# Will this change to a Trainium2 kernel pass its check?

The kernel runs 3 model parts in a row (eva02, sana, gemma270) on the 8 cores of one Trainium2 chip. It is written with Tile and Bass and kept as a source tree under src/, which a build step joins into one file. The check builds it, runs it in the instruction-level simulator with the race detector on, and compares the outputs with a reference. The source before the change passes.

## The change

~~~diff
--- a/src/eva02/layer.py
+++ b/src/eva02/layer.py
@@ -72,7 +72,7 @@
     rope.combine(m, L, "k", 1, 4, act)
     norm_in.turn_weight_parts(m, L, "v", 7, act)
     m.preload("Exp")
-def rest(m, L, cols, rows, with_half, beside_norm):
+def rest(m, L, cols, rows, with_half, beside_norm, at_end):
     clear_old(m, L)
     marks = project.project(m, L)
     project.moments(m, L, marks)
@@ -84,14 +84,16 @@
     L.zh_at, L.zhT_at = {}, {}
     hidden.normalize(m, L, 1)
     ffn.begin_down(m, rows, 2)
-    beside_norm()
+    back = beside_norm()
     warm.keep(m, 6, 3, L.half_at[1])
     hidden.turned(m, L, 1, cols, (4, 5, 6), (m.act, m.dve, m.act))
+    back()
     hidden.normalize(m, L, 0)
     own_turned = lambda half: half == 0 and hidden.turned(m, L, 0, cols, (7, 4, 5), (m.act, m.dve, m.act))
     marks = ffn.down(m, L, 1, 0, own_turned)
     part_at = pair.send_sums(m, "part", L.part_peer, L.part, C.SPANS, marks, 0)
     m.stream.hold("s_q0", part_at)
     marks = ffn.down(m, L, 0, 2)
+    at_end()
     L.y_at = pair.finish(m, L.x1, L.part_peer, part_at, L.y, C.SPANS, marks, 2, with_half)
 
--- a/src/eva02/project.py
+++ b/src/eva02/project.py
@@ -10,7 +10,6 @@
         a, b = half * 512, half * 512 + 512
         dense.begin(m, half, 512, rows.row("eva02_b_o", a, b), (0, m.const["eye"], L.own[:, a:b]))
     beside()
-    warm.keep(m, 6, 6)
 def project(m, L):
     marks = []
     views = [m.stream.use(f"e_o{i}") for i in range(3)]
--- a/src/gemma270/cache.py
+++ b/src/gemma270/cache.py
@@ -1,11 +1,13 @@
 from src.common import turn
 from src.gemma270 import config as C
 GROUPS = [(b, t, min(t + 4, C.TILES)) for b in range(C.SEQS) for t in range(0, C.TILES, 4)]
-def turn_keys(m, L, group, bank, lane):
+def turn_keys(m, L, group, bank):
     b, t0, t1 = GROUPS[group]
     sources = [L.k[:, b, t, f, :] for t in range(t0, t1) for f in range(2)]
     done = turn.blocks(m, bank, sources, [L.kv_at["k", b]])
     src = m.psum.half_words(bank, len(sources) * 128)
     dst = L.k[:, b, t0:t1, :, :].rearrange("p t f e -> p (t f e)")
-    L.keys_at = getattr(L, "keys_at", []) + [turn.out_plain(m, lane, dst, src, bank, done)]
+    def back(lane):
+        L.keys_at = getattr(L, "keys_at", []) + [turn.out_plain(m, lane, dst, src, bank, done)]
+    return back
 
--- a/src/sana/layer.py
+++ b/src/sana/layer.py
@@ -1,26 +1,31 @@
 from src.common import pair, warm
 from src.sana import config as C, ffn, mix, norm_in, project, qkv
-def to_norm(m, L, cols, rows, beside_norm, beside_state):
+def to_shares(m, L, cols, rows, beside_norm):
     L.m1.close(C.EPS)
-    qkv.begin(m, rows)
+    qkv.begin(m, rows, ("k", 2), ("v", 0))
     beside_norm()
-    warm.keep(m, 7, 2, L.m1.joined)
+    warm.keep(m, 3, 4)
     norm_in.turned(m, L, cols)
     m.dve.mark(m.nc.vector.memset(L.part, 0.0))
     qkv.keys(m, L, rows)
     qkv.values(m, L, rows)
     qkv.state(m, L)
-    got = mix.trade(m, L)
-    mix.total(m, L, got)
+    L.shares_at = mix.trade(m, L)
+def from_shares(m, L, cols, rows, beside_state, beside_norm):
+    mix.total(m, L, L.shares_at)
     qkv.queries(m, L, cols)
     beside_state()
-    warm.keep(m, 7, 6)
     project.begin(m, L, rows, 0, 1)
     mix.shares(m, L, lambda: project.begin(m, L, rows, 2))
     ffn.clear_old(m, L)
     project.project(m, L)
-def from_norm(m, L, cols, rows):
+    back = beside_norm()
+    warm.keep(m, 1, 3)
+    project.close(m, L)
+    warm.keep(m, 1, 2, L.m2.joined)
     project.turned(m, L, cols)
+    back()
+    m.stream.hold("s_down1", L.peer_at)
     ffn.up(m, L, cols)
     part_at = pair.send_sums(m, "s_part", L.part_peer, L.sent, C.SPANS, ffn.down(m, L, rows, 1, 4), 4)
     L.y_at = pair.finish(m, L.x1, L.part_peer, part_at, L.y, C.SPANS, ffn.down(m, L, rows, 0, 0), 0)
--- a/src/sana/project.py
+++ b/src/sana/project.py
@@ -1,5 +1,5 @@
 from concourse import mybir
-from src.common import dense, turn, warm
+from src.common import dense, turn
 from src.common.norm import Moments
 from src.sana import config as C
 OP = mybir.AluOpType
@@ -20,9 +20,8 @@
         m.act.wait(L.m2.piece(c, m.psum.bank(bank, C.CHUNK), done))
         L.x1_at.append(m.act.mark(m.nc.scalar.copy(L.x1[:, a:b], m.psum.bank(bank, C.CHUNK))))
         m.bank_free(L.x1_at[-1], bank)
-    warm.keep(m, 1, 4)
+def close(m, L):
     L.m2.close(C.EPS)
-    warm.keep(m, 1, 2, L.m2.joined)
 def turned(m, L, cols):
     m.act.wait(cols.ready)
     m.dve.wait(cols.ready, *L.x1_at)
--- a/src/sana/qkv.py
+++ b/src/sana/qkv.py
@@ -7,8 +7,8 @@
 OPEN = [("k", 0), ("k", 1), ("k", 2), ("v", 0)]
 def term(rows, n, c):
     return rows.row(f"sana_b_{n}", c * C.CHUNK, (c + 1) * C.CHUNK)
-def begin(m, rows):
-    for n, c in OPEN:
+def begin(m, rows, *which):
+    for n, c in which:
         dense.begin(m, BANKS[n] + c, C.CHUNK, term(rows, n, c))
 def chunk(m, L, rows, n, c):
     w = m.stream.use(f"s_{n}{c}")
--- a/src/schedule.py
+++ b/src/schedule.py
@@ -1,5 +1,5 @@
 from concourse import mybir
-from src.common import consts, order
+from src.common import consts, order, warm
 from src.common.arena import Shelf
 from src.common.exchange import Exchange
 from src.common.machine import Machine
@@ -8,7 +8,7 @@
 from src.eva02.plan import Plan as EvaPlan, loads as eva_loads
 from src.gemma270 import cache, layer as gemma, tables as gemma_tables
 from src.gemma270.plan import Plan as GemmaPlan, cols as gemma_cols, load_cache, loads as gemma_loads
-from src.sana import layer as sana, norm_in
+from src.sana import layer as sana, norm_in, qkv as sana_qkv
 from src.sana.plan import Plan as SanaPlan, loads as sana_loads
 EVA_COLS = [("eva02_g_m", 8), ("eva02_b_m", 8), ("eva02_g_hid", 11), ("eva02_b_hid", 11), ("eva02_b_q", 1), ("eva02_b_k", 1), ("eva02_b_v", 1)]
 SANA_COLS = [("sana_g_a", 9), ("sana_b_a", 9), ("sana_g_m", 9), ("sana_b_m", 9), ("sana_b_q", 9), ("sana_b_mup", 12)]
@@ -59,35 +59,39 @@
         load_cache(m, G, "k", E.early_free)
         load_cache(m, G, "v", [], [0])
         m.sp.wait(hello)
-        turn_keys = lambda groups, banks, lane=m.act: [cache.turn_keys(m, G, n, bank, lane) for n, bank in zip(groups, banks)]
-        project.trade(m, E, rows, lambda: turn_keys((0, 1, 2, 3), (2, 3, 4, 5), m.dve))
+        def turn_keys(groups, banks, *lanes):
+            back = [cache.turn_keys(m, G, n, bank) for n, bank in zip(groups, banks)]
+            return lambda: [write(lane) for write, lane in zip(back, lanes)]
+        project.trade(m, E, rows, lambda: turn_keys((0, 1), (2, 3), m.dve, m.act)())
+        scols.turn(4)
+        gcols.turn(5)
         m.sp.wait(E.recv_at)
         m.stream.issue(upto="e_down3")
-        scols.turn(3)
-        gcols.turn(4)
-        eva02.rest(m, E, cols, rows, lambda half, mark: norm_in.moments(m, S, half, mark), lambda: turn_keys([4], [7]))
+        with_half = lambda half, mark: norm_in.moments(m, S, half, mark)
+        at_end = lambda: (sana_qkv.begin(m, rows, ("k", 0), ("k", 1)), warm.keep(m, 6, 3))
+        eva02.rest(m, E, cols, rows, with_half, lambda: turn_keys([2], [7], m.act), at_end)
         load_cache(m, G, "v", [E.own_free], [1])
         m.stream.issue(upto="s_up0")
-    with m.section("sana"):
+    with m.section("sana_shares"):
         m.preload("Gelu_apprx_tanh")
         there = []
         def beside_norm():
             there.append(m.exchange.to_first("y0", y0_all, E.y, E.y_at))
-            turn_keys((5, 6), (6, 7))
-        def beside_state():
-            turn_keys((7, 8, 9), (4, 5, 3), m.dve)
-            gemma_tables.build(m, G, gcols)
-        sana.to_norm(m, S, scols, rows, beside_norm, beside_state)
-        m.stream.issue()
+            turn_keys((3, 4), (6, 7), m.act, m.act)()
+        sana.to_shares(m, S, scols, rows, beside_norm)
     with tc.manual_schedule(engines={mybir.EngineType.SP}):
-        last_sections(m, E, S, G, scols, rows, outs, there, y0_all, y1_all)
-def last_sections(m, E, S, G, scols, rows, outs, there, y0_all, y1_all):
+        last_sections(m, E, S, G, scols, gcols, rows, turn_keys, outs, there, y0_all, y1_all)
+def last_sections(m, E, S, G, scols, gcols, rows, turn_keys, outs, there, y0_all, y1_all):
     nc, wait = m.nc, m.exchange
     with m.section("y0_there"):
         wait.await_at_first(there[0], y0_all)
+        wait.pass_after(wait.sent["shares"], y0_all)
     store(nc, m.pid, outs[0], y0_all, E.y)
-    with m.section("sana_ffn"):
-        sana.from_norm(m, S, scols, rows)
+    with m.section("sana_state"):
+        beside_state = lambda: gemma_tables.build(m, G, gcols)
+        sana.from_shares(m, S, scols, rows, beside_state, lambda: turn_keys([5], [7], m.act))
+        m.stream.issue()
+        turn_keys((6, 7, 8, 9), (3, 7, 4, 5), m.act, m.dve, m.act, m.dve)()
     with m.section("gemma270_scores"):
         m.preload("Exp")
         there.append(wait.to_first("y1", y1_all, S.y, S.y_at))
~~~

## Review

The change splits sana's first half at the shares trade, moves key turns and renames sections. Does src/common/exchange.py define pass_after and the sent dictionary that the change uses, and which semaphores do the trades increment and wait on?

~~~text
$ cat -n src/common/exchange.py | sed -n '1,73p'
1	from concourse.replica_groups import get_cc_xor_peer_info, get_hbm_peer
2	from src.common.arena import FP32, WIDTH
3	ARMS, CORES = 128, 8
4	ENGINES = 8
5	def route_to_first(logical):
6	    peer = get_cc_xor_peer_info(logical, logical % CORES)
7	    mask, kept = peer.peer_dma_mask, 0
8	    for bit in range(16):
9	        if mask >> bit & 1 and kept.bit_count() < ENGINES:
10	            kept |= 1 << bit
11	    assert kept.bit_count() == ENGINES
12	    return peer.peer_pid, peer.peer_routing_id, kept
13	class Exchange:
14	    PAIR_ENGINES = 16
15	    def __init__(self, m):
16	        self.m = m
17	        self.at = 0
18	        self.sent = {}
19	    def box(self, name, shape, dtype):
20	        n = WIDTH[dtype]
21	        for d in shape[1:]:
22	            n *= d
23	        t = self.m.sbuf.place(name, shape, dtype, "mail", self.at)
24	        self.at += -(-n // 32) * 32
25	        return t
26	    def semaphores(self, name):
27	        return self.m.tc.alloc_semaphore(f"{name}_there"), self.m.tc.alloc_semaphore(f"{name}_here")
28	    def spread(self, name, out, in_, after, **pattern):
29	        m = self.m
30	        there, here = self.semaphores(name)
31	        m.pool.wait(*after)
32	        m.nc.gpsimd.remote_dma_broadcast_einops(out, in_, remote_sem=there, local_sem=here, **pattern)
33	        self.sent[name] = (here, m.nc.gpsimd.remote_dma_broadcast_local_sem_inc, None)
34	        return (there, 16, None)
35	    def hello(self, after):
36	        out = self.box("hello", [128, 8, 2], FP32)
37	        return self.spread("hello", out, self.m.const["zero"][:, 0:2], [after], repeat="R p c -> S p R c")
38	    def to_peer(self, name, out, in_, after):
39	        m, g = self.m, self.m.nc.gpsimd
40	        there, here = self.semaphores(name)
41	        m.pool.wait(*after)
42	        for arm in g.switch_core_id(n=ARMS):
43	            peer = get_hbm_peer(arm.pa)
44	            assert peer.peer_dma_mask.bit_count() == self.PAIR_ENGINES
45	            g.remote_dma(out, in_, there, here, peer.peer_pid, peer.peer_routing_id, peer.peer_dma_mask)
46	        self.sent[name] = (here, self.PAIR_ENGINES, None)
47	        return (there, self.PAIR_ENGINES, None)
48	    def to_first(self, name, whole, in_, after):
49	        m, g = self.m, self.m.nc.gpsimd
50	        there, here = self.semaphores(name)
51	        m.pool.wait(*after)
52	        for arm in g.switch_core_id(n=ARMS):
53	            rank = arm.logical % CORES
54	            if rank:
55	                g.remote_dma(whole[rank * 128 : (rank + 1) * 128, :], in_, there, here, *route_to_first(arm.logical))
56	            else:
57	                g.sem_inc(here, ENGINES)
58	        self.sent[name] = (here, ENGINES, None)
59	        m.named.append(whole)
60	        return there
61	    def await_at_first(self, there, whole):
62	        m, s = self.m, self.m.nc.sync
63	        total = (CORES - 1) * ENGINES
64	        s.wait_ge(there, (m.pid == 0) * total)
65	        s.clobber_nop([s.lower_ap(whole)])
66	        m.also[m.sp.mark(s.nop())] = [whole]
67	    def pass_after(self, mark, whole):
68	        m, s = self.m, self.m.nc.sync
69	        m.sp.wait(mark)
70	        s.keepalive_nop([s.lower_ap(whole)])
71	        m.also[m.sp.mark(s.nop())] = [whole]
72	    def settle(self, *arrivals):
73	        self.m.pool.wait(*self.sent.values(), *arrivals)
~~~

How do mark, wait, bank_free, section and preload of src/common/machine.py order instructions on each engine?

~~~text
$ cat -n src/common/machine.py | sed -n '1,77p'
1	from contextlib import contextmanager
2	from concourse import mybir
3	from src.common import arena
4	class Lane:
5	    def __init__(self, tc, engine, name):
6	        self.e = engine
7	        self.sem = tc.alloc_semaphore(f"{name}_count")
8	        self.n, self.seen, self.section = 0, {}, None
9	    def enter(self, section):
10	        self.n, self.section = 0, section
11	        self.seen = {k: v for k, v in self.seen.items() if k[1] is None}
12	    def mark(self, inst):
13	        inst.then_inc(self.sem, 1)
14	        self.n += 1
15	        return (self.sem, self.n, self.section)
16	    @property
17	    def so_far(self):
18	        return (self.sem, self.n, self.section)
19	    def wait(self, *marks):
20	        for m in marks:
21	            if isinstance(m, list):
22	                self.wait(*m)
23	            elif m is not None and m[2] in (None, self.section):
24	                sem, value, section = m
25	                key = (id(sem), section)
26	                if self.seen.get(key, 0) < value:
27	                    self.e.wait_ge(sem, value)
28	                    self.seen[key] = value
29	class Batch:
30	    def __init__(self, tc, name):
31	        self.sem = tc.alloc_semaphore(name)
32	        self.n = 0
33	    def add(self, lane, out, in_):
34	        lane.e.dma_start(out=out, in_=in_).then_inc(self.sem, 16)
35	        self.n += 16
36	    @property
37	    def all(self):
38	        return (self.sem, self.n, None)
39	class Machine:
40	    def __init__(self, tc, ins):
41	        nc = tc.nc
42	        self.tc, self.nc, self.ins = tc, nc, ins
43	        self.pe = Lane(tc, nc.tensor, "pe")
44	        self.act = Lane(tc, nc.scalar, "act")
45	        self.dve = Lane(tc, nc.vector, "dve")
46	        self.pool = Lane(tc, nc.gpsimd, "pool")
47	        self.sp = Lane(tc, nc.sync, "sp")
48	        self.lanes = (self.pe, self.act, self.dve, self.pool, self.sp)
49	        self.sbuf = arena.Sbuf(nc)
50	        self.psum = arena.Psum(nc)
51	        self.const = {}
52	        self.stream = None
53	        self.exchange = None
54	    @contextmanager
55	    def section(self, name):
56	        done = {}
57	        for lane in self.lanes:
58	            lane.enter(name)
59	        self.psum.free = [None] * 8
60	        before = {i.name for i in self.nc.all_instructions()}
61	        with self.tc.tile_critical(name=name, done=done):
62	            self.also, self.named = {}, []
63	            yield self
64	            body = [i for i in self.nc.all_instructions() if i.name not in before]
65	            mine = [*self.sbuf.touched(body), self.psum.t[:], *self.named]
66	            for lane in self.lanes[:4]:
67	                if lane.n:
68	                    done[(lane.sem, lane.n)] = mine
69	            for (sem, value, _), tensors in self.also.items():
70	                done[(sem, value)] = tensors
71	    def preload(self, function):
72	        self.nc.scalar.preload_act_table(getattr(mybir.ActivationFunctionType, function))
73	    def bank_wait(self, bank):
74	        self.pe.wait(self.psum.free[bank])
75	    def bank_free(self, mark, *banks):
76	        for b in banks:
77	            self.psum.free[b] = mark
~~~

The section code shows that Lane.wait at line 23 skips marks of other sections, and pass_after at lines 67 to 71 of exchange.py exists. The hazards to check are the shares mailbox across sections, the shares tile and banks across sections. What does src/sana/mix.py wait on in trade and total?

~~~text
$ cat -n src/sana/mix.py | sed -n '1,37p'
1	from concourse import mybir
2	from src.common import turn
3	from src.sana import config as C
4	OP = mybir.AluOpType
5	def trade(m, L):
6	    return m.exchange.spread("shares", L.shares, L.part, [L.part_at], rearrange="R p (S c) -> S p R c")
7	def total(m, L, got):
8	    m.dve.wait(got)
9	    with m.nc.allow_low_precision("the sum is fp32, the result is a matmul operand"):
10	        inst = m.nc.vector.tensor_reduce(L.total, L.shares.rearrange("p r c -> p c r"), mybir.AxisListType.X, OP.add)
11	    L.state_at = m.exchange.spread("state", L.state, L.total, [m.dve.mark(inst)], repeat="R p c -> S p (R c)")
12	    m.stream.hold("s_up1", L.state_at)
13	def shares(m, L, behind):
14	    v, t = m.nc.vector, m.nc.tensor
15	    m.pe.wait(L.state_at, L.qT_at)
16	    inst = [None] * 4
17	    for j in range(4):
18	        m.bank_wait(j)
19	    for g in range(C.GROUPS):
20	        for j in range(4):
21	            rows, at = slice(32 * j, 32 * j + 32), slice(g * C.WITH_SUM, (g + 1) * C.WITH_SUM)
22	            inst[j] = t.matmul(m.psum.bank(j)[:, at], L.qT[rows, g, :], L.state[rows, at], start=True, stop=True)
23	    done = [m.pe.mark(i) for i in inst]
24	    sums = m.psum.banks(0, 4)[:, :, 0 : C.STATE].rearrange("p j (g e) -> p j g e", e=C.WITH_SUM)
25	    m.dve.wait(*done)
26	    m.dve.wait(m.dve.mark(v.tensor_scalar(L.den, sums[:, :, :, C.HEAD], C.MIX_EPS, None, OP.add)))
27	    m.dve.wait(m.dve.mark(v.reciprocal(L.den, L.den)))
28	    out = L.mix.rearrange("p (g j e) -> p j g e", j=4, e=C.HEAD)
29	    L.mixT_at = []
30	    for bank, lane, a, b in ((4, m.act, 0, 4), (5, m.dve, 4, 9)):
31	        over = L.den[:, :, a:b].unsqueeze(3).to_broadcast([128, 4, b - a, C.HEAD])
32	        mark = m.dve.mark(v.tensor_tensor(out[:, :, a:b, :], sums[:, :, a:b, 0 : C.HEAD], over, OP.mult))
33	        turned = turn.blocks(m, bank, [L.mix[:, k * 128 : (k + 1) * 128] for k in range(a, b)], [mark])
34	        src = m.psum.half_words(bank, (b - a) * 128).rearrange("p (k t) -> p k t", t=128)
35	        L.mixT_at += [turn.out_plain(m, lane, L.mixT[:, a:b, :], src, bank, turned)] * (b - a)
36	    m.bank_free(mark, 0, 1, 2, 3)
37	    behind()
~~~

The section code shows banks start with no free mark at line 59, so each section trusts Tile for PSUM. Which banks and marks do begin, keys, values, state and queries of src/sana/qkv.py use, and is OPEN still read there?

~~~text
$ cat -n src/sana/qkv.py | sed -n '1,54p'
1	from concourse import mybir
2	from src.common import dense
3	from src.sana import config as C
4	ACT = mybir.ActivationFunctionType
5	OP = mybir.AluOpType
6	BANKS = {"k": 0, "v": 3}
7	OPEN = [("k", 0), ("k", 1), ("k", 2), ("v", 0)]
8	def term(rows, n, c):
9	    return rows.row(f"sana_b_{n}", c * C.CHUNK, (c + 1) * C.CHUNK)
10	def begin(m, rows):
11	    for n, c in OPEN:
12	        dense.begin(m, BANKS[n] + c, C.CHUNK, term(rows, n, c))
13	def chunk(m, L, rows, n, c):
14	    w = m.stream.use(f"s_{n}{c}")
15	    bias = None if (n, c) in OPEN else term(rows, n, c)
16	    done = dense.group(m, BANKS[n] + c, C.CHUNK, lambda k: L.hT[:, k, :], lambda k: w[:, k, :], range(C.KT), bias, lambda k: L.hT_at[k], first=bias is not None)
17	    m.stream.done(f"s_{n}{c}", done)
18	    return done
19	def keys(m, L, rows):
20	    for c in range(C.CHUNKS):
21	        m.act.wait(chunk(m, L, rows, "k", c))
22	        mark = m.act.mark(m.nc.scalar.activation(L.k[:, c * C.CHUNK : (c + 1) * C.CHUNK], m.psum.bank(c, C.CHUNK), ACT.Relu, bias=m.const["zero"][:, 0:1]))
23	        m.bank_free(mark, c)
24	    L.k_at = mark
25	def values(m, L, rows):
26	    m.dve.mark(m.nc.vector.memset(L.v[:, :, C.HEAD : C.WITH_SUM], 1.0))
27	    for c in range(C.CHUNKS):
28	        m.dve.wait(chunk(m, L, rows, "v", c))
29	        src = m.psum.bank(3 + c, C.CHUNK).rearrange("p (h e) -> p h e", e=C.HEAD)
30	        mark = m.dve.mark(m.nc.vector.tensor_copy(L.v[:, c * 12 : (c + 1) * 12, 0 : C.HEAD], src))
31	        m.bank_free(mark, 3 + c)
32	    L.v_at = mark
33	def state(m, L):
34	    m.pe.wait(L.k_at, L.v_at)
35	    m.bank_wait(6)
36	    for h in range(C.HEADS):
37	        g, j = divmod(h, 4)
38	        out = m.psum.bank(6)[32 * j : 32 * j + 32, g * C.WITH_SUM : (g + 1) * C.WITH_SUM]
39	        inst = m.nc.tensor.matmul(out, L.k[:, h * 32 : h * 32 + 32], L.v[:, h, :], start=True, stop=True)
40	    m.dve.wait(m.pe.mark(inst))
41	    L.part_at = m.dve.mark(m.nc.vector.tensor_copy(L.part[:, 0 : C.STATE], m.psum.bank(6, C.STATE)))
42	    m.bank_free(L.part_at, 6)
43	def queries(m, L, cols):
44	    L.qT_at = []
45	    for c in range(C.CHUNKS):
46	        w = m.stream.use(f"s_q{c}")
47	        done = dense.turned(m, c, lambda k, t: w[:, k, t * 128 : (t + 1) * 128], lambda k: L.hT[:, k, :], range(3), range(C.KT))
48	        m.stream.done(f"s_q{c}", done)
49	        m.act.wait(done, cols.ready)
50	        for t in range(3):
51	            src = m.psum.bank(c)[:, t * 128 : (t + 1) * 128]
52	            mark = m.act.mark(m.nc.scalar.activation(L.qT[:, c * 3 + t, :], src, ACT.Relu, bias=cols.col("sana_b_q", c * 3 + t), scale=1.0))
53	        m.bank_free(mark, c)
54	        L.qT_at.append(mark)
~~~

The changed turn_keys uses src/common/turn.py in two halves. Which bank waits does blocks take, and where does out_plain set the bank free?

~~~text
$ cat -n src/common/turn.py | sed -n '1,40p'
1	from concourse import mybir
2	OP = mybir.AluOpType
3	ACT = mybir.ActivationFunctionType
4	def blocks(m, bank, sources, after=()):
5	    m.pe.wait(m.const["eye_at"], *after)
6	    m.bank_wait(bank)
7	    out = m.psum.half_words(bank)
8	    for i, src in enumerate(sources):
9	        n = src.shape[1]
10	        inst = m.nc.tensor.transpose(out[0:n, i * 128 : i * 128 + src.shape[0]], src, m.const["eye"][0 : src.shape[0], 0 : src.shape[0]])
11	    return m.pe.mark(inst)
12	def out_scaled(m, lane, bank, pieces, after):
13	    lane.wait(after)
14	    marks = []
15	    for at, dst, scale, bias, *rows in pieces:
16	        src = m.psum.half_words(bank)[rows[0] if rows else slice(0, 128), at : at + dst.shape[1]]
17	        if lane is m.act:
18	            inst = m.nc.scalar.activation(dst, src, ACT.Identity, bias=bias, scale=scale)
19	        else:
20	            inst = m.nc.vector.tensor_scalar(dst, src, scale, bias, OP.mult, OP.add)
21	        marks.append(lane.mark(inst))
22	    m.bank_free(marks[-1], bank)
23	    return marks
24	def out_plain(m, lane, dst, src, bank, after):
25	    lane.wait(after)
26	    inst = m.nc.scalar.copy(dst, src) if lane is m.act else m.nc.vector.tensor_copy(dst, src)
27	    mark = lane.mark(inst)
28	    m.bank_free(mark, bank)
29	    return mark
30	def normalized(m, moments, x, z, out, pieces, scale, bias, again=()):
31	    marks, done = {}, []
32	    for ks, _, _ in pieces:
33	        cols = slice(ks[0] * 128, ks[-1] * 128 + 128)
34	        done.append(moments.rows(z[:, cols], x[:, cols]))
35	    for (ks, bank, lane), ready in zip(pieces, done):
36	        turned = blocks(m, bank, [z[:, k * 128 : (k + 1) * 128] for k in ks], [ready])
37	        places = [(i, k) for i, k in enumerate(ks)] + [(ks.index(b), k) for b, k in again if b in ks]
38	        got = out_scaled(m, lane, bank, [(i * 128, out[:, k, :], scale(k), bias(k)) for i, k in places], turned)
39	        marks |= {k: mark for (_, k), mark in zip(places, got)}
40	    return [marks[k] for k in sorted(marks)]
~~~

The change calls warm.keep on bank 6 with 3 at the end of eva02, on 3 with 4 in sana_shares, and on 1 in sana_state. What does src/common/warm.py write, and does it wait for the bank to be free?

~~~text
$ cat -n src/common/warm.py | sed -n '1,6p'
1	def keep(m, bank, count, *after):
2	    m.pe.wait(*after)
3	    m.bank_wait(bank)
4	    for _ in range(count):
5	        inst = m.nc.tensor.matmul(m.psum.bank(bank), m.const["hot"][:, 0, :], m.const["spare_row"], start=True, stop=True)
6	    m.bank_free(m.pe.mark(inst), bank)
~~~

The accumulations opened by dense.begin now start in the eva02 section for k chunks 0 and 1. Does src/common/dense.py wait for the bank at begin, and does group with first False continue the same bank?

~~~text
$ cat -n src/common/dense.py | sed -n '1,27p'
1	def group(m, bank, cols, lhs, rhs, tiles, bias=None, ready=lambda k: None, first=True, last=True):
2	    t = m.nc.tensor
3	    out = m.psum.bank(bank, cols)
4	    if first:
5	        m.bank_wait(bank)
6	    for i, k in enumerate(tiles):
7	        m.pe.wait(ready(k))
8	        inst = t.matmul(out, lhs(k), rhs(k), start=first and i == 0, stop=last and bias is None and i == len(tiles) - 1, skip_group_check=not first)
9	    if bias is not None:
10	        hot, row = bias
11	        inst = t.matmul(out, hot, row, start=False, stop=last)
12	    return m.pe.mark(inst)
13	def begin(m, bank, cols, *terms):
14	    m.bank_wait(bank)
15	    (hot, row), *others = terms
16	    m.nc.tensor.matmul(m.psum.bank(bank, cols), hot, row, start=True, stop=False, skip_group_check=True)
17	    for at, lhs, rhs in others:
18	        m.nc.tensor.matmul(m.psum.bank(bank)[:, at : at + rhs.shape[1]], lhs, rhs, start=False, stop=False, skip_group_check=True)
19	def turned(m, bank, lhs, rhs, tiles, ks, ready=lambda k: None):
20	    m.bank_wait(bank)
21	    for i, tile in enumerate(tiles):
22	        for j, k in enumerate(ks):
23	            m.pe.wait(ready(k))
24	            w = lhs(k, tile)
25	            out = m.psum.bank(bank)[0 : w.shape[1], i * 128 : (i + 1) * 128]
26	            inst = m.nc.tensor.matmul(out, w, rhs(k), start=j == 0, stop=j == len(ks) - 1)
27	    return m.pe.mark(inst)
~~~

The eva02 end now runs two begins before pair.finish. Which banks and marks do send_sums and finish of src/common/pair.py use, and what do they free?

~~~text
$ cat -n src/common/pair.py | sed -n '1,21p'
1	from concourse import mybir
2	OP = mybir.AluOpType
3	def send_sums(m, name, box, tile, spans, marks, base):
4	    sent = []
5	    for i, (a, b) in enumerate(spans):
6	        lane = (m.act, m.dve)[i % 2]
7	        lane.wait(marks[i])
8	        copy = m.nc.scalar.copy if lane is m.act else m.nc.vector.tensor_copy
9	        sent.append(lane.mark(copy(tile[:, a:b], m.psum.bank(base + i, b - a))))
10	        m.bank_free(sent[-1], base + i)
11	    return m.exchange.to_peer(name, box, tile, sent)
12	def finish(m, x, box, box_at, y, spans, marks, base, with_span=lambda i, mark: None):
13	    v, out = m.nc.vector, []
14	    m.dve.wait(box_at)
15	    m.dve.wait(m.dve.mark(v.tensor_tensor(x, x, box, OP.add)))
16	    for i, (a, b) in enumerate(spans):
17	        m.dve.wait(marks[i])
18	        out.append(m.dve.mark(v.tensor_tensor(y[:, a:b], m.psum.bank(base + i, b - a), x[:, a:b], OP.add)))
19	        m.bank_free(out[-1], base + i)
20	        with_span(i, out[-1])
21	    return out
~~~

The lines read show a hazard: v chunk 0 is opened in bank 3 (qkv.py lines 6 to 12), then warm.keep(m, 3, 4) restarts bank 3 with start=True. Other hazards to check are bank 7, the split shares and the double sp marks. What values do spare_row and hot of src/common/consts.py hold?

~~~text
$ cat -n src/common/consts.py | sed -n '1,39p'
1	import numpy as np
2	from concourse import mybir
3	from src.common.arena import BF16, FP32, Shelf
4	from src.common.machine import Batch
5	OP = mybir.AluOpType
6	def swap_matrix():
7	    p = np.zeros((128, 128), np.float32)
8	    for i in range(0, 128, 2):
9	        p[i + 1, i] = -1.0
10	        p[i, i + 1] = 1.0
11	    return p
12	def place(m, shelf):
13	    c = m.const
14	    c["raw"] = shelf.put("raw", [128, 256], FP32)
15	    c["eye32"] = c["raw"][:, 0:128]
16	    c["pair"] = shelf.put("pair", [128, 256], BF16)
17	    c["eye"], c["swap"] = c["pair"][:, 0:128], c["pair"][:, 128:256]
18	    for name, n, dtype in (("ones", 128, BF16), ("ones32", 128, FP32), ("zero", 8, FP32), ("minus_half", 16, FP32), ("spare", 8, FP32), ("eps_share", 1, FP32), ("eps", 1, FP32)):
19	        c[name] = shelf.put(name, [128, n], dtype)
20	    c["hot"] = shelf.put("hot", [128, 4, 128], BF16)
21	    c["spare_row"] = c["hot"].rearrange("p a b -> p (a b)")
22	def load(m, lane):
23	    table = m.nc.inline_tensor(np.concatenate([np.eye(128, dtype=np.float32), swap_matrix()], axis=1), name="eye_swap")
24	    batch = Batch(m.tc, "eye_load")
25	    batch.add(lane, m.const["raw"], table[:, :])
26	    m.preload("Sqrt")
27	    m.const["eye32_at"] = batch.all
28	def build(m):
29	    nc, c = m.nc, m.const
30	    for name, value in (("ones", 1.0), ("ones32", 1.0), ("zero", 0.0), ("minus_half", -0.5), ("eps_share", 256e-6 / 640), ("eps", 1e-6)):
31	        c["ones_at"] = m.pool.mark(nc.gpsimd.memset(c[name], value))
32	    m.pool.wait(c["ones_at"])
33	    m.pool.mark(nc.gpsimd.tensor_tensor(c["spare"][:, 0:1], c["ones32"][:, 0:1], c["minus_half"][:, 0:1], OP.pow))
34	    hot = c["hot"]
35	    m.dve.wait(m.dve.mark(nc.vector.memset(hot, 0.0)))
36	    for i in range(4):
37	        c["hot_at"] = m.dve.mark(nc.vector.memset(hot[32 * i : 32 * i + 1, i, :], 1.0))
38	    m.act.wait(c["eye32_at"])
39	    c["eye_at"] = m.act.mark(nc.scalar.copy(c["pair"], c["raw"]))
~~~

Lines 20 to 37 of consts.py give hot[0, 0, :] as 1 and spare_row as hot flattened, so keep leaves 1 in columns 0 to 127 of bank 3. Between the begin and the v matmuls of sana_shares stands norm_in.turned. Which banks does src/sana/norm_in.py use, and could one of them be an open bank from 0 to 3?

~~~text
$ cat -n src/sana/norm_in.py | sed -n '1,15p'
1	from src.common import turn
2	from src.common.norm import Moments
3	from src.sana import config as C
4	def moments(m, L, half, after):
5	    if half == 0:
6	        L.m1 = Moments(m, L.shelf, "s_m1", 3)
7	        L.m1.piece(2, L.y0[:, 0:128], after)
8	    L.m1.piece(half, L.y0[:, half * 512 : half * 512 + 512], after)
9	def turned(m, L, cols):
10	    m.act.wait(cols.ready)
11	    m.dve.wait(cols.ready)
12	    pieces = [((0, 1, 2, 3), 4, m.act), ((4, 5, 6, 7), 5, m.dve)]
13	    L.hT_at = turn.normalized(
14	        m, L.m1, L.y0, L.z, L.hT, pieces, lambda k: cols.col("sana_g_a", k), lambda k: cols.col("sana_b_a", k), [(0, 8)]
15	    )
~~~

norm_in uses banks 4 and 5. Bank 7 is claimed by the turn of group 2 and then by own_turned, which calls turned of src/eva02/hidden.py. Does turned of that file wait on the bank through blocks, so that back before it gives a usable free mark?

~~~text
$ cat -n src/eva02/hidden.py | sed -n '1,36p'
1	from concourse import mybir
2	from src.common import turn
3	from src.eva02 import config as C
4	OP = mybir.AluOpType
5	def join(m, L, g):
6	    v, dve = m.nc.vector, m.dve
7	    mine, theirs, t = L.half[:, g, :], L.half_peer[g], L.both[:, g, :]
8	    dve.wait(L.peer_half_at[1 - g])
9	    half = dve.mark(v.tensor_scalar(L.theirs[:, g, :], theirs, 0.5, None, OP.mult))
10	    dve.wait(L.half_at[g], half)
11	    a = dve.mark(v.tensor_scalar(t[:, 2:3], mine[:, 0:1], theirs[:, 0:1], None, OP.subtract))
12	    b = dve.mark(v.scalar_tensor_tensor(t[:, 0:2], mine, 0.5, L.theirs[:, g, :], OP.mult, OP.add))
13	    dve.wait(a, b)
14	    dve.wait(dve.mark(v.tensor_scalar(t[:, 2:3], t[:, 2:3], t[:, 2:3], 0.25, OP.mult, OP.mult)))
15	    out = L.hrstd[:, g : g + 1]
16	    summed = dve.mark(v.tensor_scalar(out, t[:, 1:2], t[:, 2:3], C.EPS, OP.add, OP.add))
17	    m.pool.wait(summed)
18	    return m.pool.mark(m.nc.gpsimd.tensor_tensor(out, out, m.const["minus_half"][:, 0:1], OP.pow))
19	def normalize(m, L, g):
20	    m.dve.wait(join(m, L, g))
21	    L.zh_at[g] = []
22	    for c in range(C.HID_CHUNKS):
23	        x = slice(c * C.CHUNK, (c + 1) * C.CHUNK)
24	        inst = m.nc.vector.tensor_scalar(L.zh[:, g, x], L.hid[:, g, x], L.both[:, g, 0:1], L.hrstd[:, g : g + 1], OP.subtract, OP.mult)
25	        L.zh_at[g].append(m.dve.mark(inst))
26	def turned(m, L, g, cols, banks, lanes):
27	    L.zhT_at[g] = [None] * C.HID_KT
28	    spans = [(k * 128, k * 128 + 128) for k in range(C.HID_KT - 1)] + [(C.HID - 128, C.HID)]
29	    for ks, bank, lane in zip((range(0, 3), range(3, 7), range(7, 11)), banks, lanes):
30	        done = turn.blocks(m, bank, [L.zh[:, g, a:b] for a, b in spans[ks[0] : ks[-1] + 1]], [L.zh_at[g][(spans[ks[-1]][1] - 1) // C.CHUNK]])
31	        pieces = []
32	        for j, k in enumerate(ks):
33	            rows = slice(C.OLD if k == C.HID_KT - 1 else 0, 128)
34	            pieces.append((j * 128, L.zhT[rows, g, k, :], cols.col("eva02_g_hid", k)[rows, :], cols.col("eva02_b_hid", k)[rows, :], rows))
35	        for k, mark in zip(ks, turn.out_scaled(m, lane, bank, pieces, done)):
36	            L.zhT_at[g][k] = mark
~~~

CHUNK decides how much of bank 3 belongs to v chunk 0. Which values do CHUNK, CHUNKS and HEAD have in src/sana/config.py?

~~~text
$ grep -rnE . src/sana/config.py
1:D, HID, HEADS, HEAD = 1152, 2880 // 2, 36, 32
2:EPS, MIX_EPS = 1e-5, 1e-6
3:KT = D // 128
4:CHUNK = 384
5:CHUNKS = D // CHUNK
6:SPANS = tuple((c * CHUNK, (c + 1) * CHUNK) for c in range(CHUNKS))
7:UP = [(a, min(a + CHUNK, HID)) for a in range(0, HID, CHUNK)]
8:HID_KT = -(-HID // 128)
9:OLD = 128 * HID_KT - HID
10:WITH_SUM = HEAD + 1
11:GROUPS = HEADS // 4
12:STATE = GROUPS * WITH_SUM
13:SHARE = -(-STATE // 8)
14:Y_WIDTH = 1024
~~~

config.py gives CHUNK 384. hidden.py waits on bank 7 through blocks. Tolerance and bias values were not shown. Does the clobbered bank 3 decide the outcome?

## Verdict

1. The change opens v chunk 0 in sana_shares through qkv.begin(("k", 2), ("v", 0)). BANKS in sana/qkv.py line 6 puts it in bank 3, where dense.begin writes the bias with start=True, stop=False.
2. The old filler was warm.keep(m, 7, 2, joined), in bank 7. The new one is warm.keep(m, 3, 4), after that begin. warm.py line 5 writes the whole bank with start=True, so the bias is replaced; bank_wait finds no mark.
3. consts.py lines 20 to 37: hot[0, 0, :] is 1 and spare_row is hot flattened, so bank 3 is left with 1 in columns 0 to 127 and 0 beyond. OPEN still lists ("v", 0), so chunk passes bias None and first=False, and the matmuls add onto that. Heads 0 to 3 (HEAD 32) get v plus 1, and chunk 0 lacks its bias. PE order makes this no race.
4. Bank 7 in eva02: back frees it before own_turned waits through blocks. Banks 0 and 1: send_sums frees them, finish uses 2 and 3, norm_in uses 4 and 5. Both are closed.
5. Shares: the arrival mark has section None, so total still waits. This hazard is closed.
6. How Tile treats two SP counts for y0_all, and ordering between sections, are open. Both are weighed as likely harmless.

Forecast: wrong values.

## The check

~~~text
tile_stack_eva02_sana_gemma270.py: 43 modules, 2022 lines
Relative error of output 0 in the simulator: 4.547e-03
Relative error of output 1 in the simulator: 8.879e-01
Relative error of output 2 in the simulator: 9.088e-01
E   AssertionError: relative error 8.878843e-01 > 2e-2 in output 1
E   assert 0.8878843252544847 < 0.02
1 failed
~~~

## Finding the cause

The check gave relative errors of 4.547e-03, 8.879e-01 and 9.088e-01 for outputs 0, 1 and 2, so eva02 is sound and sana is where it goes wrong. Does the changed to_shares use bank 4 between qkv.begin and norm_in.turned?

~~~text
$ cat -n src/sana/layer.py | sed -n '1,31p'
1	from src.common import pair, warm
2	from src.sana import config as C, ffn, mix, norm_in, project, qkv
3	def to_shares(m, L, cols, rows, beside_norm):
4	    L.m1.close(C.EPS)
5	    qkv.begin(m, rows, ("k", 2), ("v", 0))
6	    beside_norm()
7	    warm.keep(m, 3, 4)
8	    norm_in.turned(m, L, cols)
9	    m.dve.mark(m.nc.vector.memset(L.part, 0.0))
10	    qkv.keys(m, L, rows)
11	    qkv.values(m, L, rows)
12	    qkv.state(m, L)
13	    L.shares_at = mix.trade(m, L)
14	def from_shares(m, L, cols, rows, beside_state, beside_norm):
15	    mix.total(m, L, L.shares_at)
16	    qkv.queries(m, L, cols)
17	    beside_state()
18	    project.begin(m, L, rows, 0, 1)
19	    mix.shares(m, L, lambda: project.begin(m, L, rows, 2))
20	    ffn.clear_old(m, L)
21	    project.project(m, L)
22	    back = beside_norm()
23	    warm.keep(m, 1, 3)
24	    project.close(m, L)
25	    warm.keep(m, 1, 2, L.m2.joined)
26	    project.turned(m, L, cols)
27	    back()
28	    m.stream.hold("s_down1", L.peer_at)
29	    ffn.up(m, L, cols)
30	    part_at = pair.send_sums(m, "s_part", L.part_peer, L.sent, C.SPANS, ffn.down(m, L, rows, 1, 4), 4)
31	    L.y_at = pair.finish(m, L.x1, L.part_peer, part_at, L.y, C.SPANS, ffn.down(m, L, rows, 0, 0), 0)
~~~

Line 7 of src/sana/layer.py is the keep on bank 3; no line between begin and norm_in.turned names bank 4, and norm_in.turned takes 4 through blocks, which waits for the free mark. Does moving the filler to bank 4 bring outputs 1 and 2 within 2e-2?

The message names output 1 with relative error 8.879e-01, while output 0 is at 4.547e-03. Line 5 of src/sana/layer.py opens v chunk 0: BANKS["v"] is 3, so dense.begin writes the bias row into bank 3 with stop=False. Line 7, warm.keep(m, 3, 4), then runs four matmuls with start=True over the whole of bank 3. That drops the bias and leaves hot[:, 0, :] times spare_row, which is 1 in columns 0 to 127 and 0 in the rest. ("v", 0) is in OPEN, so qkv.chunk passes bias None and first=False and adds onto it. Heads 0 to 3 of v then carry 1 in place of their bias and heads 4 to 11 carry 0 in place of theirs, and the shares, the mix and output 1 follow; output 2 is computed from S.y. The change set it off by moving the filler from bank 7 to bank 3.

~~~diff
--- a/src/sana/layer.py
+++ b/src/sana/layer.py
@@ -4,7 +4,7 @@
     L.m1.close(C.EPS)
     qkv.begin(m, rows, ("k", 2), ("v", 0))
     beside_norm()
-    warm.keep(m, 3, 4)
+    warm.keep(m, 4, 4)
     norm_in.turned(m, L, cols)
     m.dve.mark(m.nc.vector.memset(L.part, 0.0))
     qkv.keys(m, L, rows)
~~~

The kernel likely passes: bank 4 holds no open sum at that point, norm_in.turned waits for it through blocks, and bank 3 keeps its bias until the v matmuls. Outputs 1 and 2 likely fall to an error below 2e-2, and output 0 likely stays at 4.547e-03.

~~~text
tile_stack_eva02_sana_gemma270.py: 43 modules, 2022 lines
Relative error of output 0 in the simulator: 4.547e-03
Relative error of output 1 in the simulator: 4.138e-03
Relative error of output 2 in the simulator: 5.430e-03
1 passed
~~~

## Why

In the changed src/sana/layer.py, qkv.begin opens v chunk 0 in PSUM bank 3 with its bias and stop=False, and warm.keep(m, 3, 4) then writes the whole of bank 3 with start=True. The bias is replaced by 1 in columns 0 to 127 and 0 beyond, and the v matmuls add onto that with first=False. dense.begin records no mark in psum.free, so the bank_wait in warm.keep found nothing to wait for. The changed kernel gave output 1 an error of 8.879e-01; with only the filler moved to bank 4 it passed at 4.138e-03. The runs do not separate the lost bias from the added 1. In these runs, a filler on a bank with an open sum spoiled the values, while fillers on banks without one, 7 before the change and 4 after the fix, left them right.

Read before the verdict: src/common/exchange.py:1-73, src/common/machine.py:1-77, src/sana/mix.py:1-37, src/sana/qkv.py:1-54, src/common/turn.py:1-40, src/common/warm.py:1-6, src/common/dense.py:1-27, src/common/pair.py:1-21, src/common/consts.py:1-39, src/sana/norm_in.py:1-15, src/eva02/hidden.py:1-36.
